# Will this change to a Trainium2 kernel pass its check?

The kernel runs 3 model parts in a row (jina, sd15, granite350) on the 8 cores of one Trainium2 chip. It is written with Tile and Bass and kept as a source tree under src/, which a build step joins into one file. The check builds it, runs it in the instruction-level simulator with the race detector on, and compares the outputs with a reference. The source before the change passes.

## The change

~~~diff
--- a/src/common/consts.py
+++ b/src/common/consts.py
@@ -1,6 +1,6 @@
 from types import SimpleNamespace
 import numpy as np
-from concourse import bass, mybir
+from concourse import mybir
 from src.common.arena import F32
 from src.common.section import Section
 ALU = mybir.AluOpType
@@ -8,40 +8,29 @@
     r = arena.consts
     c = SimpleNamespace()
     c.eye, c.ones = r.place("eye", [128, 128]), r.place("ones", [128, 128])
-    c.ramp = r.place("ramp", [128, 128], F32)
-    c.shift = r.place("shift", [128, 2], F32)
-    c.shift_row, c.own_row = r.place("shift_row", [1, 2], F32), r.place("own_row", [1, 5])
+    c.slope_row = r.place("slope_row", [1, 3])
     c.eps = {e: r.place(f"eps{e}", [128, 1], F32) for e in (1e-05, 1e-06)}
-    c.raw = [r.place(f"vec_raw{i}", [128, 128]) for i in range(2)]
-    c.vec = [r.place(f"vec{i}", [128, 128], F32) for i in range(2)]
+    c.raw = [r.place(f"vec_raw{i}", [128, 128]) for i in range(3)]
+    c.vec = [r.place(f"vec{i}", [128, n], F32) for i, n in enumerate((8, 128, 128))]
     return c
-def load_own(k):
-    c = k.const
-    shift = k.nc.inline_tensor(np.array([[0.0, 1.0], [-1.0, 0.0]], np.float32), name="parity_table")
-    k.stream.load("load_own", [
-        (c.shift_row, c.shift_row[:], shift[bass.ds(k.parity, 1), :]), (c.own_row, c.own_row[:, 0:3], k.ins["jina_slope"][:].unsqueeze(0)),
-    ])
-def spread_own(k, bank):
+def spread_slopes(k, bank):
     c, slope = k.const, k.jina.slope
-    with Section(k, "own", c.shift_row, c.own_row, c.ones, c.shift, slope, bank) as s:
-        d = s.dve(k.dve.tensor_copy(out=c.own_row[:, 3:5], in_=c.shift_row[:]))
-        k.pe.wait_ge(s.DVE, d)
-        n = s.pe(k.pe.matmul(bank[:, 0:5], lhsT=c.ones[0:1, :], rhs=c.own_row[:], start=True, stop=True))
+    with Section(k, "slopes", c.slope_row, c.ones, slope, bank) as s:
+        n = s.pe(k.pe.matmul(bank[:, 0:3], lhsT=c.ones[0:1, :], rhs=c.slope_row[:], start=True, stop=True))
         k.dve.wait_ge(s.PE, n)
         s.dve(k.dve.tensor_scalar(out=slope[:], in0=bank[:, 0:3], scalar1=-1.0, scalar2=None, op0=ALU.mult))
-        s.dve(k.dve.tensor_copy(out=c.shift[:], in_=bank[:, 3:5]))
 def make(k):
-    c = k.const
+    c, ramp = k.const, k.granite.shift
     with Section(k, "consts", *c.eps.values()) as s:
         d = s.dve(k.dve.memset(c.ones[:], 1.0))
         s.out(s.DVE, d, c.ones)
-        n = s.pool(k.pool.iota(c.ramp[:], [[1, 128]], base=0, channel_multiplier=-1, allow_small_or_imprecise_dtypes=True))
+        n = s.pool(k.pool.iota(ramp[:], [[1, 128]], base=0, channel_multiplier=-1, allow_small_or_imprecise_dtypes=True))
         for t in c.raw:
             d = s.dve(k.dve.memset(t[:], 0.0))
             s.out(s.DVE, d, t)
         k.dve.wait_ge(s.POOL, n)
-        d = s.dve(k.dve.tensor_scalar(out=c.eye[:], in0=c.ramp[:], scalar1=0.0, scalar2=None, op0=ALU.is_equal))
-        s.out(s.DVE, d, c.eye, c.ramp)
+        d = s.dve(k.dve.tensor_scalar(out=c.eye[:], in0=ramp[:], scalar1=0.0, scalar2=None, op0=ALU.is_equal))
+        s.out(s.DVE, d, c.eye, ramp)
         for e, t in c.eps.items():
             s.dve(k.dve.memset(t[:], e))
 
--- a/src/common/vectors.py
+++ b/src/common/vectors.py
@@ -1,9 +1,9 @@
 from src.common import mm
 from src.common.section import Section
 REPEATED = ("granite350_cos", "granite350_sin")
-def table(early, late):
+def table(*tiles):
     rows = {}
-    for tile, layer in enumerate((early, late)):
+    for tile, layer in enumerate(tiles):
         at = 0
         for name, widths in layer:
             rows[name] = (tile, at, widths)
@@ -27,9 +27,10 @@
 def make(k, tile, bank):
     c = k.const
     with Section(k, "vectors", c.raw[tile], c.eye, c.vec[tile], bank) as s:
-        n = s.pe(mm.turn(k, bank[:, 0:128], c.raw[tile][:], c.eye[:]))
+        cols = c.vec[tile].shape[1]
+        n = s.pe(mm.turn(k, bank[:, 0:cols], c.raw[tile][:], c.eye[:, 0:cols]))
         k.act.wait_ge(s.PE, n)
-        s.act(k.act.copy(out=c.vec[tile][:], in_=bank[:, 0:128]))
+        s.act(k.act.copy(out=c.vec[tile][:], in_=bank[:, 0:cols]))
 def tile_of(k, name):
     return k.const.vec[k.vec_rows[name][0]]
 def column(k, name, i=0, rows=128):
--- a/src/granite/keys.py
+++ b/src/granite/keys.py
@@ -30,7 +30,7 @@
 def rotation(k):
     t, c = k.granite, k.const
     cos, sin = (vectors.column(k, f"granite350_{x}") for x in ("cos", "sin"))
-    with Section(k, "g_rotation", t.rot, t.shift, t.q2, c.eye, c.vec[1]) as s:
+    with Section(k, "g_rotation", t.rot, t.shift, t.q2, c.eye, c.vec[2]) as s:
         d = s.dve(k.dve.tensor_scalar(out=t.shift[:], in0=t.shift[:], scalar1=sin, scalar2=None, op0=ALU.mult))
         k.dve.wait_ge(s.DVE, d)
         s.dve(k.dve.scalar_tensor_tensor(out=t.rot[:], in0=c.eye[:], scalar=cos, in1=t.shift[:], op0=ALU.mult, op1=ALU.add))
--- a/src/jina/attend.py
+++ b/src/jina/attend.py
@@ -4,17 +4,17 @@
 from src.common.section import Section
 ACT, ALU = mybir.ActivationFunctionType, mybir.AluOpType
 def gaps(k):
-    t, shift = k.jina, k.const.shift
-    with Section(k, "j_gaps", t.gap, shift) as s:
-        n = s.pool(k.pool.iota(t.gap[:], [[0, 2], [2, 640]], base=-512, channel_multiplier=-2, allow_small_or_imprecise_dtypes=True))
+    t = k.jina
+    with Section(k, "j_gaps", t.gap) as s:
+        n = s.pool(k.pool.iota(t.gap[:], [[1, 3], [2, 640]], base=-513, channel_multiplier=-2, allow_small_or_imprecise_dtypes=True))
         k.act.wait_ge(s.POOL, n)
-        for i in range(2):
-            s.act(k.act.activation(out=t.gap[:, i, :], in_=t.gap[:, i, :], func=ACT.Abs, bias=shift[:, i : i + 1]))
+        s.act(k.act.activation(out=t.gap[:], in_=t.gap[:], func=ACT.Abs))
 def biases(k):
     t = k.jina
+    gap = t.gap[:, bass.ds(1 - k.pool_parity, 2), :]
     with Section(k, "j_bias", t.gap, t.slope, *t.bias) as s:
         for c in range(3):
-            s.dve(k.dve.tensor_scalar(out=t.bias[c][:], in0=t.gap[:], scalar1=t.slope[:, c : c + 1], scalar2=None, op0=ALU.mult))
+            s.pool(k.pool.tensor_scalar(out=t.bias[c][:], in0=gap, scalar1=t.slope[:, c : c + 1], scalar2=None, op0=ALU.mult))
 def window(slot):
     return slice(256 - 128 * slot, 640 - 128 * slot)
 def units(p, first):
@@ -24,12 +24,11 @@
     ]
 def scores(k, u, bank):
     t = k.jina
-    rows = slice(64, 128) if u.c == 1 else slice(0, 64)
-    q, key = (t.q_c, t.k_c) if u.c == 2 else (t.q_ab, t.k_ab)
+    q, key = t.q[u.c], t.kq_c if u.c == 2 else t.k_ab
     cols = bass.ds(k.pe_parity * 384 + 128 * u.slot, 128) if u.c == 2 else slice(128 * u.slot, 128 * u.slot + 128)
     with Section(k, "j_scores", q, key, bank) as s:
         for lo, hi in ((0, 512), (512, 768)):
-            last = k.pe.matmul(bank[:, lo:hi], lhsT=q[rows, cols], rhs=key[rows, lo:hi], start=True, stop=True)
+            last = k.pe.matmul(bank[:, lo:hi], lhsT=q[:, cols], rhs=key[:, lo:hi], start=True, stop=True)
         s.pe(last)
 def weigh(k, u, bank):
     t, b = k.jina, u.b
@@ -62,18 +61,18 @@
         s.out(s.PE, n, t.p[b], diag)
 def mix(k, u):
     t, p, pt, half = k.jina, u.p, k.jina.pt[u.d], u.p.part.half
-    bank = k.ps.b6 if u.c == 2 else k.ps.b7
-    rows = slice(64, 128) if u.c == 1 else slice(0, 64)
-    out = bank[0:64, 384:512] if u.c == 2 else bank[rows, 0:128]
+    bank, at, first = ((k.ps.b7, 0, 0), (k.ps.b7, 128, 0), (k.ps.b6, 0, 128))[u.c]
     with Section(k, "j_mix", t.v, bank, *([k.const.vec[0], p.mix] if u.c else [])) as s:
-        n = s.pe(mm.acc(k, out, ((t.v[:, j, 64 * u.c : 64 * u.c + 64], pt[:, 128 * j : 128 * j + 128]) for j in range(6))))
+        v = lambda j: t.v[:, 192 * j + first : 192 * j + first + 128]
+        n = s.pe(mm.acc(k, bank[:, at : at + 128], ((v(j), pt[:, 128 * j : 128 * j + 128]) for j in range(6))))
         s.out(s.PE, n, pt)
         if u.c == 0:
             return
         blocks = 128 // half
         dst = p.mix[:, blocks * u.i : blocks * (u.i + 1), :]
-        split = lambda ap: ap.rearrange("p (s i) -> p s i", i=half)
         k.act.wait_ge(s.PE, n)
-        part, src, rows = (dst[:, :, 0:half], bank[:, 0:128], 128) if u.c == 1 else (dst[0:64, :, half : 2 * half], out, 64)
-        s.act(k.act.activation(out=part, in_=split(src), func=ACT.Identity, bias=vectors.column(k, "jina_b_v", u.c - 1, rows)))
+        low, high = slice(0, 64), slice(64, 128)
+        for rows, col, to, chunk in ((low, 0, 0, 0), (high, 128, 0, 0)) if u.c == 1 else ((low, 0, half, 1),):
+            src = bank[rows, col : col + 128].rearrange("p (s i) -> p s i", i=half)
+            s.act(k.act.activation(out=dst[rows, :, to : to + half], in_=src, func=ACT.Identity, bias=vectors.column(k, "jina_b_v", chunk)[rows]))
 
--- a/src/jina/config.py
+++ b/src/jina/config.py
@@ -9,8 +9,8 @@
     **{f"jina_b_{x}": (ALL,) for x in ("gate", "up")},
     "jina_w_down": (ALL, None),
 }
+HEAD_VECTORS = [(f"jina_b_{x}", (128, 64)) for x in "qkv"]
 VECTORS = [
-    *((f"jina_b_{x}", (128, 64)) for x in "qkv"),
     *((f"jina_{x}", (128,) * 6) for x in ("b_o", "g_a", "b_a", "b_down", "g_m", "b_m")),
     *((f"jina_b_{x}", (128,) * 3) for x in ("gate", "up")),
 ]
--- a/src/jina/load.py
+++ b/src/jina/load.py
@@ -6,6 +6,7 @@
 def keys(k):
     t, (_, _, wk), (_, _, wq) = k.jina, _weight(k, k.jina.wk, "k"), _weight(k, k.jina.wq, "q")
     k.stream.load("j_load_wk", [
+        (k.const.slope_row, k.const.slope_row[:], k.ins["jina_slope"][:].unsqueeze(0)),
         (t.wk, t.wk[:], wk[:, :, 0:128]), (t.wc, t.wc[:, :, 0:64], wk[:, :, 128:192]), (t.wc, t.wc[:, :, 64:128], wq[:, :, 128:192]),
     ], "act")
 def positions(k):
@@ -14,7 +15,7 @@
     k.stream.load("j_load_x", [(t.x[i], t.x[i][:], x[i // 3, i % 3]) for i in range(6)])
 def others(k):
     t, (_, _, wq) = k.jina, _weight(k, k.jina.wq, "q")
-    k.stream.load("j_load_wqv", [(t.wq, t.wq[:], wq[:, :, 0:128]), _weight(k, t.wv, "v")])
+    k.stream.load("j_load_wqv", [_weight(k, t.wv, "v"), (t.wq, t.wq[:], wq[:, :, 0:128])], "act")
 def own(k):
     t, ins = k.jina, k.ins
     loads, at = [], 0
--- a/src/jina/mixer.py
+++ b/src/jina/mixer.py
@@ -7,14 +7,20 @@
 def banks(k, p):
     return (k.ps.P1, k.ps.b6) if p.part.first == 0 else (k.ps.P0, k.ps.b5)
 def own_rows(k):
-    t, bank, eye = k.jina, k.ps.P1, k.const.eye
-    with Section(k, "j_own", t.xo, t.xo_t, bank, eye, k.const.vec[0]) as s:
-        for m in range(TILES):
-            last = mm.turn(k, bank[:, 128 * m : 128 * m + 96], t.xo[:, 128 * m : 128 * m + 128], eye[0:96, 0:96])
-        n = s.pe(last)
-        k.dve.wait_ge(s.PE, n)
-        view = bank[:, 0:768].rearrange("p (m r) -> p m r", m=TILES)[:, :, 0:96]
-        s.dve(k.dve.tensor_tensor(out=t.xo_t[:], in0=view, in1=vectors.columns(k, "jina_b_o", TILES, 96), op=ALU.add))
+    t, bank, eye = k.jina, k.ps.b6, k.const.eye
+    with Section(k, "j_own", t.xo, t.xo_t, bank, eye, k.const.vec[1]) as s:
+        for half in range(2):
+            if half:
+                k.pe.wait_ge(s.DVE, d)
+            for m in range(3):
+                at = 128 * (3 * half + m)
+                last = mm.turn(k, bank[:, 96 * m : 96 * m + 96], t.xo[:, at : at + 128], eye[0:96, 0:96])
+            n = s.pe(last)
+            k.dve.wait_ge(s.PE, n)
+            tiles = slice(3 * half, 3 * half + 3)
+            d = s.dve(k.dve.tensor_tensor(
+                out=t.xo_t[:, tiles], in0=bank[:, 0:288].rearrange("p (m r) -> p m r", m=3), in1=vectors.columns(k, "jina_b_o", TILES, 96)[:, tiles], op=ALU.add
+            ))
 def _added(k, s, p, n, base):
     rows = p.part.rows
     view = banks(k, p)[0][:, 0 : TILES * rows].rearrange("p (m r) -> p m r", m=TILES)
@@ -40,7 +46,7 @@
         gain=f"jina_g_{x}", bias=f"jina_b_{x}", eps=EPS, outs=outs,
     )
 def add_bias(k, p):
-    with Section(k, "j_bias_down", p.x1, k.const.vec[0]) as s:
+    with Section(k, "j_bias_down", p.x1, k.const.vec[1]) as s:
         s.dve(k.dve.tensor_tensor(out=p.x1[:], in0=p.x1[:], in1=vectors.columns(k, "jina_b_down", TILES, p.part.rows), op=ALU.add))
 def total(k, p):
     wide, _ = banks(k, p)
--- a/src/jina/plan.py
+++ b/src/jina/plan.py
@@ -12,6 +12,7 @@
     for p in (t.crit, t.rest):
         _rows(p, r)
         _feed(p, r)
+    t.gap = arena.region("jina_rows", t.crit.scratch).place("j_gap", [128, 3, 640], F32)
     t.xo = r.place("j_xo", [96, D])
     t.xo_t = r.place("j_xo_t", [128, TILES, 96], F32)
     t.y_s = r.place("s_y", [32, 640])
@@ -21,18 +22,13 @@
     t.x_t = r.place("j_x_t", [128, TILES, D])
     t.wk, t.wq, t.wc = (r.place(f"j_w{x}", [128, TILES, 128]) for x in "kqc")
     t.wv = r.place("j_wv", [128, TILES, 192])
-    at = r.used
-    t.gap = r.place("j_gap", [128, 2, 640], F32)
-    after, r.used = r.used, at
-    third = r.place("j_s2", [128, D], F32), r.place("j_p2", [128, D])
-    r.used = after
     t.slope = r.place("j_slope", [128, 3], F32)
     t.bias = [r.place(f"j_bias{c}", [128, 2, 640], F32) for c in range(3)]
-    t.k_ab, t.k_c = r.place("j_k_ab", [128, D]), r.place("j_k_c", [64, D])
-    t.q_ab, t.q_c = r.place("j_q_ab", [128, 384]), r.place("j_q_c", [64, D])
-    t.v = r.place("j_v", [128, 6, 192])
-    t.s = [*(r.place(f"j_s{i}", [128, D], F32) for i in range(2)), third[0]]
-    t.p = [*(r.place(f"j_p{i}", [128, D]) for i in range(2)), third[1]]
+    t.k_ab, t.kq_c = r.place("j_k_ab", [128, D]), r.place("j_kq_c", [128, D])
+    t.q = [r.place("j_q_a", [128, 384]), r.place("j_q_b", [128, 384]), r.place("j_q_c", [128, D])]
+    t.v = r.place("j_v", [128, 6 * 192 + 64])
+    t.s = [r.place(f"j_s{i}", [128, D], F32) for i in range(3)]
+    t.p = [r.place(f"j_p{i}", [128, D]) for i in range(3)]
     t.pt = [r.place(f"j_pt{i}", [128, D]) for i in range(2)]
     t.diag = [r.place(f"j_diag{i}", [128, 128]) for i in range(2)]
     t.low, t.sum, t.inv = ([r.place(f"j_{x}{i}", [128, 1], F32) for i in range(3)] for x in ("low", "sum", "inv"))
--- a/src/jina/qkv.py
+++ b/src/jina/qkv.py
@@ -2,62 +2,65 @@
 from src.common import mm, vectors
 from src.common.section import Section
 ACT, ALU = mybir.ActivationFunctionType, mybir.AluOpType
-def turn(k):
-    t = k.jina
-    with Section(k, "j_turn_x", *t.x, t.x_t, k.const.eye, k.ps.P0, k.ps.P1) as s:
-        _turn(k, s)
-def keys(k):
-    t = k.jina
-    with Section(k, "j_keys", t.x_t, t.wk, k.ps.P0) as s:
-        s.pe(_features(k, k.ps.P0, t.wk))
 def project(k):
+    t, ps, c = k.jina, k.ps, k.const
+    used = (*t.x, t.x_t, t.wk, t.wq, t.wc, t.wv, t.k_ab, t.kq_c, *t.q, t.v, c.eye, c.vec[0], ps.P0, ps.P1, ps.b4, ps.b5, ps.b6, ps.b7)
+    with Section(k, "j_qkv", *used) as s:
+        left = _turn(k, s, 0, None)
+        for i in range(6):
+            turned = left
+            if i < 5:
+                left = _turn(k, s, i + 1, turned)
+            else:
+                k.pe.wait_ge(s.ACT, turned[0])
+                k.pe.wait_ge(s.DVE, turned[1])
+            n = _block(k, s, i)
+            if i == 1 or i == 3:
+                k.act.wait_ge(s.PE, n)
+                s.act(k.act.copy(out=t.v[:, 192 * (i - 1) : 192 * (i + 1)], in_=(ps.b6 if i == 1 else ps.b7)[:, 0:384]))
+            if i == 3:
+                _leave(k, s, n, 0, 512)
+        mine = bass.ds(k.pe_parity * 384, 384)
+        q = s.pe(mm.acc(k, ps.b4[:, 0:384], ((t.wq[:, f, :], t.x_t[:, f, mine]) for f in range(6))))
+        _leave(k, s, n, 512, 768)
+        third = s.total[s.ACT]
+        s.act(k.act.copy(out=t.v[:, 960:1152], in_=ps.P1[:, 768:960]))
+        bias = lambda i, rows: vectors.column(k, "jina_b_q", i)[rows]
+        k.dve.wait_ge(s.PE, q)
+        for h, rows in enumerate((slice(0, 64), slice(64, 128))):
+            s.dve(k.dve.tensor_scalar(out=t.q[h][rows, :], in0=ps.b4[rows, 0:384], scalar1=bias(0, rows), scalar2=0.125, op0=ALU.add, op1=ALU.mult))
+        s.dve(k.dve.tensor_copy(out=t.v[:, 768:960], in_=ps.P0[:, 768:960]))
+        k.dve.wait_ge(s.ACT, third + 1)
+        s.dve(k.dve.tensor_scalar(out=t.q[2][0:64, :], in0=ps.P1[64:128, 0:768], scalar1=bias(1, slice(0, 64)), scalar2=0.125, op0=ALU.add, op1=ALU.mult))
+def _turn(k, s, i, left):
     t, ps = k.jina, k.ps
-    used = (t.x_t, t.wq, t.wc, t.k_ab, t.k_c, t.q_ab, t.q_c, k.const.vec[0], ps.P0, ps.P1, ps.b4)
-    with Section(k, "j_qkv", *used) as s:
-        _project(k, s)
-def _turn(k, s):
-    t, free = k.jina, []
-    for i in range(6):
-        bank = (k.ps.P0, k.ps.P1)[i % 2]
-        if i >= 2:
-            k.pe.wait_ge(*free[i - 2])
-        for f in range(6):
-            last = mm.turn(k, bank[:, 128 * f : 128 * f + 128], t.x[i][:, 128 * f : 128 * f + 128], k.const.eye[:])
+    if left:
+        k.pe.wait_ge(s.ACT, left[0])
+        k.pe.wait_ge(s.DVE, left[1])
+    at = slice(128 * i, 128 * i + 128)
+    for bank, first, count in ((ps.b4, 0, 4), (ps.b5, 4, 2)):
+        for f in range(count):
+            last = mm.turn(k, bank[:, 128 * f : 128 * f + 128], t.x[i][:, 128 * (first + f) : 128 * (first + f) + 128], k.const.eye[:])
         n = s.pe(last)
-        dst, src = t.x_t[:, :, 128 * i : 128 * i + 128], bank[:, 0:768].rearrange("p (f r) -> p f r", f=6)
-        if i % 2:
+        src = bank[:, 0 : 128 * count].rearrange("p (f r) -> p f r", f=count)
+        if first == 0:
             k.act.wait_ge(s.PE, n)
-            free.append((s.ACT, s.act(k.act.copy(out=dst, in_=src))))
+            a = s.act(k.act.copy(out=t.x_t[:, 0:4, at], in_=src))
         else:
             k.dve.wait_ge(s.PE, n)
-            free.append((s.DVE, s.dve(k.dve.tensor_copy(out=dst, in_=src))))
-def _features(k, ps, w):
-    t = k.jina
-    for a, b in ((0, 512), (512, 768)):
-        last = mm.acc(k, ps[:, a:b], ((w[:, f, :], t.x_t[:, f, a:b]) for f in range(6)))
-    return last
-def _project(k, s):
+            d = s.dve(k.dve.tensor_copy(out=t.x_t[:, 4:6, at], in_=src))
+    return a, d
+def _block(k, s, i):
     t, ps = k.jina, k.ps
-    col = lambda name, i, rows: vectors.column(k, name, i, rows)
-    s.dve(k.dve.tensor_scalar(out=t.k_ab[:], in0=ps.P0[:, 0:768], scalar1=col("jina_b_k", 0, 128), scalar2=None, op0=ALU.add))
-    mine = bass.ds(k.pe_parity * 384, 384)
-    n = s.pe(mm.acc(k, ps.b4[:, 0:384], ((t.wq[:, f, :], t.x_t[:, f, mine]) for f in range(6))))
+    at = slice(128 * i, 128 * i + 128)
+    for bank, w in ((ps.P0, t.wk), (ps.P1, t.wc)):
+        mm.acc(k, bank[:, at], ((w[:, f, :], t.x_t[:, f, at]) for f in range(6)))
+    bank, first = ((ps.b6, 0), (ps.b6, 192), (ps.b7, 0), (ps.b7, 192), (ps.P0, 768), (ps.P1, 768))[i]
+    return s.pe(mm.acc(k, bank[:, first : first + 192], ((t.x_t[:, f, at], t.wv[:, f, :]) for f in range(6))))
+def _leave(k, s, n, lo, hi):
+    t, ps = k.jina, k.ps
     k.dve.wait_ge(s.PE, n)
-    s.dve(k.dve.tensor_scalar(out=t.q_ab[:], in0=ps.b4[:, 0:384], scalar1=col("jina_b_q", 0, 128), scalar2=0.125, op0=ALU.add, op1=ALU.mult))
-    n = s.pe(_features(k, ps.P1, t.wc))
+    s.dve(k.dve.tensor_scalar(out=t.k_ab[:, lo:hi], in0=ps.P0[:, lo:hi], scalar1=vectors.column(k, "jina_b_k", 0), scalar2=None, op0=ALU.add))
     k.act.wait_ge(s.PE, n)
-    s.act(k.act.activation(out=t.k_c[:], in_=ps.P1[0:64, 0:768], func=ACT.Identity, bias=col("jina_b_k", 1, 64)))
-    k.dve.wait_ge(s.PE, n)
-    s.dve(k.dve.tensor_scalar(out=t.q_c[:], in0=ps.P1[64:128, 0:768], scalar1=col("jina_b_q", 1, 64), scalar2=0.125, op0=ALU.add, op1=ALU.mult))
-def values(k):
-    t, ps = k.jina, k.ps
-    banks = (ps.b6, ps.b7, ps.b5)
-    with Section(k, "j_values", t.x_t, t.wv, t.v, *banks) as s:
-        for i, bank in enumerate(banks):
-            for j in range(2):
-                block = slice(128 * (2 * i + j), 128 * (2 * i + j) + 128)
-                last = mm.acc(k, bank[:, 192 * j : 192 * j + 192], ((t.x_t[:, f, block], t.wv[:, f, :]) for f in range(6)))
-            n = s.pe(last)
-            k.act.wait_ge(s.PE, n)
-            s.act(k.act.copy(out=t.v[:, 2 * i : 2 * i + 2, :].rearrange("p a c -> p (a c)"), in_=bank[:, 0:384]))
+    s.act(k.act.activation(out=t.kq_c[:, lo:hi], in_=ps.P1[:, lo:hi], func=ACT.Identity, bias=vectors.column(k, "jina_b_k", 1)))
 
--- a/src/schedule.py
+++ b/src/schedule.py
@@ -28,7 +28,7 @@
     k.jina = j_plan.place(k.arena)
     k.sd15 = s_plan.place(k.arena, k.jina)
     k.granite = g_plan.place(k.arena, k.jina)
-    k.vec_rows = vectors.table(jina.VECTORS, sd15.VECTORS + granite.VECTORS)
+    k.vec_rows = vectors.table(jina.HEAD_VECTORS, jina.VECTORS, sd15.VECTORS + granite.VECTORS)
     with tc.manual_schedule():
         _begin(k)
         _jina(k)
@@ -41,36 +41,31 @@
 def _begin(k):
     name = lambda layer: [n for n, _ in layer]
     t, ps = k.jina, k.ps
+    k.pe_parity, k.pool_parity = (e.snap(e.partition_id() & 1) for e in (k.pe, k.pool))
     j_load.keys(k)
+    j_load.positions(k)
     consts.make(k)
-    k.dve.memset(k.sd15.wcq[:, :, 640:688], 0.0)
-    k.dve.memset(t.wo_c[64:128], 0.0)
+    vectors.load(k, name(jina.HEAD_VECTORS), "act")
+    j_load.others(k)
+    for view in (t.q[0][64:128], t.q[1][0:64], t.q[2][64:128], t.v[:, 1152:1216], t.wo_c[64:128], k.sd15.wcq[:, :, 640:688]):
+        k.dve.memset(view, 0.0)
     for p in (t.crit, t.rest):
         k.dve.memset(p.mix[:], 0.0)
-    k.pe_parity = k.pe.snap(k.pe.partition_id() & 1)
-    j_load.positions(k)
+    j_attend.gaps(k)
+    ffn.table(k, ffn.LOGS)
+    vectors.load(k, name(jina.VECTORS), "sp")
     k.pid = k.sp.partition_id()
-    k.parity = k.sp.snap(k.pid & 1)
-    consts.load_own(k)
-    j_load.others(k)
-    vectors.load(k, name(jina.VECTORS)[:3], "act")
-    ffn.table(k, ffn.LOGS)
-    warm(k, ps.b7, 4)
-    vectors.load(k, name(jina.VECTORS)[3:], "sp")
-    j_qkv.turn(k)
-    j_qkv.keys(k)
-    consts.spread_own(k, ps.b6)
-    j_attend.gaps(k)
-    vectors.make(k, 0, ps.b7)
     j_load.own(k)
     s_load.memory(k)
     s_load.own(k, None)
     vectors.load(k, name(sd15.VECTORS + granite.VECTORS), "sp")
     g_keys.shift_table(k)
     s_load.cross(k, None)
+    consts.spread_slopes(k, ps.b6)
+    vectors.make(k, 0, ps.b7)
+    j_attend.biases(k)
     j_qkv.project(k)
-    j_attend.biases(k)
-    j_mixer.own_rows(k)
+    vectors.make(k, 1, ps.b7)
 def _keys(k):
     next(k.keys)
 def _drip(k, n):
@@ -86,8 +81,8 @@
             j_attend.scores(k, u[n + 1], pair[(n + 1) % 2])
         if n < 9:
             j_attend.weigh(k, u[n], pair[n % 2])
-        if n == 0:
-            j_qkv.values(k)
+        if n == 1:
+            j_mixer.own_rows(k)
         if n == 7:
             g_load.past_keys(k, 0, token.drop(k))
         if 1 <= n < 10:
@@ -117,7 +112,7 @@
     exchange.scatter(k, crit.sums[:], crit.all[:])
     s_memory.make(k)
     exchange.gather(k, k.sd15.cross[:], k.sd15.pack[:], "side")
-    vectors.make(k, 1, ps.b4)
+    vectors.make(k, 2, ps.b4)
     j_mixer.total(k, crit)
     g_load.queries(k, 0, token.drop(k))
     _norm(k, j_mixer.job(k, crit, "m"), lambda: warm(k, ps.P1, 3, 512))
--- a/src/sd15/cross.py
+++ b/src/sd15/cross.py
@@ -21,7 +21,7 @@
     )
 def add_bias(k, name):
     t = k.sd15
-    with Section(k, "s_bias", t.x, k.const.vec[1]) as s:
+    with Section(k, "s_bias", t.x, k.const.vec[2]) as s:
         s.dve(k.dve.tensor_tensor(out=t.x[:], in0=t.x[:], in1=vectors.columns(k, name, TILES, ROWS), op=ALU.add))
 def total(k):
     t, bank = k.sd15, k.ps.P1
--- a/src/sd15/own.py
+++ b/src/sd15/own.py
@@ -13,7 +13,7 @@
     )
 def residual(k, y0):
     t = k.sd15
-    with Section(k, "s_residual", y0, t.x, k.const.vec[1]) as s:
+    with Section(k, "s_residual", y0, t.x, k.const.vec[2]) as s:
         s.dve(k.dve.tensor_tensor(out=t.x[:], in0=y0[:, 0:TILES, :], in1=vectors.columns(k, "sd15_b_o", TILES, ROWS), op=ALU.add))
 def _every(k):
     return k.sd15.all[:, :, 0 : TILES * ROWS].rearrange("p r (m i) -> p m r i", m=TILES)
~~~

## Review

The diff reorders _begin in src/schedule.py, puts the j_load_wqv load on the "act" queue, places j_gap in crit.scratch and splits the vectors into three tiles. This read of src/schedule.py is to find which steps stand before and after the changed ones, and which helper names lead to the tiles' other users.

~~~text
$ cat -n src/schedule.py | sed -n '1,80p'
1	from src.common import consts, exchange, ffn, norm, rows_out, token, vectors
2	from src.common.ctx import Ctx
3	from src.common.warm import warm
4	from src.granite import attend as g_attend
5	from src.granite import config as granite
6	from src.granite import feed as g_feed
7	from src.granite import keys as g_keys
8	from src.granite import load as g_load
9	from src.granite import plan as g_plan
10	from src.granite import project as g_project
11	from src.jina import attend as j_attend
12	from src.jina import config as jina
13	from src.jina import load as j_load
14	from src.jina import mixer as j_mixer
15	from src.jina import plan as j_plan
16	from src.jina import qkv as j_qkv
17	from src.sd15 import config as sd15
18	from src.sd15 import cross as s_cross
19	from src.sd15 import feed as s_feed
20	from src.sd15 import load as s_load
21	from src.sd15 import memory as s_memory
22	from src.sd15 import own as s_own
23	from src.sd15 import plan as s_plan
24	FLAT = "p m r -> p (m r)"
25	def run(tc, ins, outs):
26	    k = Ctx(tc, ins, outs)
27	    k.const = consts.place(k.arena)
28	    k.jina = j_plan.place(k.arena)
29	    k.sd15 = s_plan.place(k.arena, k.jina)
30	    k.granite = g_plan.place(k.arena, k.jina)
31	    k.vec_rows = vectors.table(jina.VECTORS, sd15.VECTORS + granite.VECTORS)
32	    with tc.manual_schedule():
33	        _begin(k)
34	        _jina(k)
35	        _sd15(k)
36	        _granite(k)
37	def _norm(k, job, gap):
38	    norm.center(k, job)
39	    gap()
40	    norm.finish(k, job)
41	def _begin(k):
42	    name = lambda layer: [n for n, _ in layer]
43	    t, ps = k.jina, k.ps
44	    j_load.keys(k)
45	    consts.make(k)
46	    k.dve.memset(k.sd15.wcq[:, :, 640:688], 0.0)
47	    k.dve.memset(t.wo_c[64:128], 0.0)
48	    for p in (t.crit, t.rest):
49	        k.dve.memset(p.mix[:], 0.0)
50	    k.pe_parity = k.pe.snap(k.pe.partition_id() & 1)
51	    j_load.positions(k)
52	    k.pid = k.sp.partition_id()
53	    k.parity = k.sp.snap(k.pid & 1)
54	    consts.load_own(k)
55	    j_load.others(k)
56	    vectors.load(k, name(jina.VECTORS)[:3], "act")
57	    ffn.table(k, ffn.LOGS)
58	    warm(k, ps.b7, 4)
59	    vectors.load(k, name(jina.VECTORS)[3:], "sp")
60	    j_qkv.turn(k)
61	    j_qkv.keys(k)
62	    consts.spread_own(k, ps.b6)
63	    j_attend.gaps(k)
64	    vectors.make(k, 0, ps.b7)
65	    j_load.own(k)
66	    s_load.memory(k)
67	    s_load.own(k, None)
68	    vectors.load(k, name(sd15.VECTORS + granite.VECTORS), "sp")
69	    g_keys.shift_table(k)
70	    s_load.cross(k, None)
71	    j_qkv.project(k)
72	    j_attend.biases(k)
73	    j_mixer.own_rows(k)
74	def _keys(k):
75	    next(k.keys)
76	def _drip(k, n):
77	    for _ in range(n):
78	        next(k.drip, None)
79	def _attention(k):
80	    crit, rest = k.jina.crit, k.jina.rest
~~~

The lines show make, load_own and the vector loads in order, and vectors.load is called with names per layer. The diff gives vectors.table three tiles and vec[0] eight columns. Read src/common/vectors.py whole: how many raw rows does each layer take, and can columns reach past eight?

~~~text
$ cat -n src/common/vectors.py | sed -n '1,50p'
1	from src.common import mm
2	from src.common.section import Section
3	REPEATED = ("granite350_cos", "granite350_sin")
4	def table(early, late):
5	    rows = {}
6	    for tile, layer in enumerate((early, late)):
7	        at = 0
8	        for name, widths in layer:
9	            rows[name] = (tile, at, widths)
10	            at += len(widths)
11	        assert at <= 128, at
12	    return rows
13	def load(k, names, queue):
14	    loads = []
15	    for name in names:
16	        tile, at, widths = k.vec_rows[name]
17	        raw, src, done = k.const.raw[tile], k.ins[name], 0
18	        if name in REPEATED:
19	            loads.append((raw, raw[at : at + 1, :].rearrange("a (i w) -> a i w", w=32), src[:, :].unsqueeze(1).to_broadcast([1, 4, 32])))
20	        elif len(set(widths)) == 1:
21	            loads.append((raw, raw[at : at + len(widths), 0 : widths[0]], src[:].rearrange("(a w) -> a w", w=widths[0])))
22	        else:
23	            for i, w in enumerate(widths):
24	                loads.append((raw, raw[at + i : at + i + 1, 0:w], src[done : done + w].unsqueeze(0)))
25	                done += w
26	    k.stream.load("load_vectors", loads, queue)
27	def make(k, tile, bank):
28	    c = k.const
29	    with Section(k, "vectors", c.raw[tile], c.eye, c.vec[tile], bank) as s:
30	        n = s.pe(mm.turn(k, bank[:, 0:128], c.raw[tile][:], c.eye[:]))
31	        k.act.wait_ge(s.PE, n)
32	        s.act(k.act.copy(out=c.vec[tile][:], in_=bank[:, 0:128]))
33	def tile_of(k, name):
34	    return k.const.vec[k.vec_rows[name][0]]
35	def column(k, name, i=0, rows=128):
36	    tile, at, _ = k.vec_rows[name]
37	    return k.const.vec[tile][0:rows, at + i : at + i + 1]
38	def columns(k, name, count, n):
39	    tile, at, _ = k.vec_rows[name]
40	    return k.const.vec[tile][:, at : at + count].unsqueeze(2).to_broadcast([128, count, n])
~~~

The diff places j_gap in the region jina_rows at t.crit.scratch and the schedule lines show j_plan.place called before s_plan and g_plan. Read src/jina/plan.py whole: which tiles lie in crit.scratch, and which placement order sets the bytes of the rows, feed and gap tiles?

~~~text
$ cat -n src/jina/plan.py | sed -n '1,80p'
1	from types import SimpleNamespace
2	from src.common.arena import F32
3	from src.jina.config import CRIT, D, HIDDEN, REST, TILES
4	def place(arena):
5	    t = SimpleNamespace(crit=SimpleNamespace(part=CRIT), rest=SimpleNamespace(part=REST))
6	    _attention(t, arena.region("jina_attn"))
7	    w = arena.region("jina_weights")
8	    t.wo_ab, t.wo_c = (w.place(f"j_wo_{x}", [128, 4, D]) for x in ("ab", "c"))
9	    t.w_gate, t.w_up = (w.place(f"j_w_{x}", [128, TILES, HIDDEN]) for x in ("gate", "up"))
10	    t.w_down = w.place("j_w_down", [128, HIDDEN // 128, D])
11	    r = arena.region("jina_rows")
12	    for p in (t.crit, t.rest):
13	        _rows(p, r)
14	        _feed(p, r)
15	    t.xo = r.place("j_xo", [96, D])
16	    t.xo_t = r.place("j_xo_t", [128, TILES, 96], F32)
17	    t.y_s = r.place("s_y", [32, 640])
18	    return t
19	def _attention(t, r):
20	    t.x = [r.place(f"j_x{i}", [128, D]) for i in range(6)]
21	    t.x_t = r.place("j_x_t", [128, TILES, D])
22	    t.wk, t.wq, t.wc = (r.place(f"j_w{x}", [128, TILES, 128]) for x in "kqc")
23	    t.wv = r.place("j_wv", [128, TILES, 192])
24	    at = r.used
25	    t.gap = r.place("j_gap", [128, 2, 640], F32)
26	    after, r.used = r.used, at
27	    third = r.place("j_s2", [128, D], F32), r.place("j_p2", [128, D])
28	    r.used = after
29	    t.slope = r.place("j_slope", [128, 3], F32)
30	    t.bias = [r.place(f"j_bias{c}", [128, 2, 640], F32) for c in range(3)]
31	    t.k_ab, t.k_c = r.place("j_k_ab", [128, D]), r.place("j_k_c", [64, D])
32	    t.q_ab, t.q_c = r.place("j_q_ab", [128, 384]), r.place("j_q_c", [64, D])
33	    t.v = r.place("j_v", [128, 6, 192])
34	    t.s = [*(r.place(f"j_s{i}", [128, D], F32) for i in range(2)), third[0]]
35	    t.p = [*(r.place(f"j_p{i}", [128, D]) for i in range(2)), third[1]]
36	    t.pt = [r.place(f"j_pt{i}", [128, D]) for i in range(2)]
37	    t.diag = [r.place(f"j_diag{i}", [128, 128]) for i in range(2)]
38	    t.low, t.sum, t.inv = ([r.place(f"j_{x}{i}", [128, 1], F32) for i in range(3)] for x in ("low", "sum", "inv"))
39	def _rows(p, r):
40	    n, rows = p.part.name, p.part.rows
41	    p.mix = r.place(f"j_mix_{n}", [128, 8, rows])
42	    p.mix_in = r.place(f"j_mix_in_{n}", [128, 8, rows])
43	    p.x1 = r.place(f"j_x1_{n}", [128, TILES, rows], F32)
44	    p.x1_b = r.place(f"j_x1_b_{n}", [128, TILES, rows])
45	    p.all = r.place(f"j_all_{n}", [128, 8, TILES * rows])
46	    p.sums = r.place(f"j_sums_{n}", [128, 8, TILES * rows])
47	    p.y_t = r.place(f"j_y_t_{n}", [128, TILES, rows])
48	    p.y = r.place(f"j_y_{n}", [rows, D])
49	    p.z, p.c, p.w = (r.place(f"j_{x}_{n}", [128, TILES, rows], F32) for x in "zcw")
50	    p.z_b, p.q = (r.place(f"j_{x}_{n}", [128, TILES, rows]) for x in ("z_b", "q"))
51	    p.r = r.place(f"j_r_{n}", [128, 2, rows], F32)
52	def _feed(p, r):
53	    n, rows = p.part.name, p.part.count
54	    p.scratch = r.used
55	    p.big = [[r.place(f"j_f{i}{j}_{n}", [128, rows], F32) for i in range(3)] for j in range(2 if rows == 256 else 1)]
56	    p.hid = [r.place(f"j_hid{m}_{n}", [128, rows]) for m in range(3)]
~~~

Vectors lines show rows 0 to 5 of raw[0] for q, k and v, and plan.py shows crit.scratch holds big and hid; the crit count is not shown. This grep over src asks which lines use scratch, arena regions, vec by index, the renamed or dropped names, and the crit part's sizes.

~~~text
$ grep -rnE '\.vec\[|tile_of|scratch|region\(|const\.(shift|ramp|own_row|raw)|k\.parity|k_c\b|q_c\b|q_ab|CRIT|Part\(|def turn|\.count\b' src
src/schedule.py:53:    k.parity = k.sp.snap(k.pid & 1)
src/common/mm.py:6:def turn(k, out, src, eye):
src/common/norm.py:11:    with Section(k, "center", *j.src, t.c, t.w, t.q, j.bank, k.const.ones, vectors.tile_of(k, j.gain)) as s:
src/common/norm.py:30:    with Section(k, "finish", t.w, t.q, t.r, t.c, j.bank, k.const.ones, k.const.eps[j.eps], vectors.tile_of(k, j.bias)) as s:
src/common/norm.py:43:    with Section(k, "rms", *j.src, t.w, t.q, t.r, j.bank, k.const.ones, k.const.eps[j.eps], vectors.tile_of(k, j.gain)) as s:
src/common/arena.py:46:        self.consts, self.tokens = self.region("const"), self.region("tokens")
src/common/arena.py:47:    def region(self, name, skip=0):
src/common/rows_out.py:4:def turn(k, y_t, y, tiles, rows, bank):
src/common/consts.py:22:        (c.shift_row, c.shift_row[:], shift[bass.ds(k.parity, 1), :]), (c.own_row, c.own_row[:, 0:3], k.ins["jina_slope"][:].unsqueeze(0)),
src/common/vectors.py:17:        raw, src, done = k.const.raw[tile], k.ins[name], 0
src/common/vectors.py:29:    with Section(k, "vectors", c.raw[tile], c.eye, c.vec[tile], bank) as s:
src/common/vectors.py:32:        s.act(k.act.copy(out=c.vec[tile][:], in_=bank[:, 0:128]))
src/common/vectors.py:33:def tile_of(k, name):
src/common/vectors.py:34:    return k.const.vec[k.vec_rows[name][0]]
src/common/vectors.py:37:    return k.const.vec[tile][0:rows, at + i : at + i + 1]
src/common/vectors.py:40:    return k.const.vec[tile][:, at : at + count].unsqueeze(2).to_broadcast([128, count, n])
src/common/ffn.py:12:    return (net.every, net.gate, net.up, *tmp.values(), *(net.hid[m] for m in tiles), *([vectors.tile_of(k, f"{net.name}_b_up")] if gelu else []))
src/common/ffn.py:111:    with Section(k, "ffn_gate", g, q, u, vectors.tile_of(k, f"{net.name}_b_gate"), k.ps.b4) as s:
src/common/ffn.py:114:    with Section(k, "ffn_up", *net.tmp[m % len(net.tmp)], net.hid[m], vectors.tile_of(k, f"{net.name}_b_up"), k.ps.b5) as s:
src/jina/config.py:19:        self.name, self.first, self.count, self.slots = name, first, count, slots
src/jina/config.py:21:CRIT = Part("crit", 0, 256, (0,))
src/jina/config.py:22:REST = Part("rest", 256, 512, (1, 2))
src/jina/plan.py:3:from src.jina.config import CRIT, D, HIDDEN, REST, TILES
src/jina/plan.py:5:    t = SimpleNamespace(crit=SimpleNamespace(part=CRIT), rest=SimpleNamespace(part=REST))
src/jina/plan.py:6:    _attention(t, arena.region("jina_attn"))
src/jina/plan.py:7:    w = arena.region("jina_weights")
src/jina/plan.py:11:    r = arena.region("jina_rows")
src/jina/plan.py:31:    t.k_ab, t.k_c = r.place("j_k_ab", [128, D]), r.place("j_k_c", [64, D])
src/jina/plan.py:32:    t.q_ab, t.q_c = r.place("j_q_ab", [128, 384]), r.place("j_q_c", [64, D])
src/jina/plan.py:53:    n, rows = p.part.name, p.part.count
src/jina/plan.py:54:    p.scratch = r.used
src/jina/mixer.py:11:    with Section(k, "j_own", t.xo, t.xo_t, bank, eye, k.const.vec[0]) as s:
src/jina/mixer.py:43:    with Section(k, "j_bias_down", p.x1, k.const.vec[0]) as s:
src/jina/attend.py:7:    t, shift = k.jina, k.const.shift
src/jina/attend.py:28:    q, key = (t.q_c, t.k_c) if u.c == 2 else (t.q_ab, t.k_ab)
src/jina/attend.py:52:def turn(k, u):
src/jina/attend.py:68:    with Section(k, "j_mix", t.v, bank, *([k.const.vec[0], p.mix] if u.c else [])) as s:
src/jina/load.py:22:        rows = ins["jina_x"][p.first : p.first + p.count, :].rearrange("(r i two) f -> r two i f", r=8, two=2)
src/jina/qkv.py:5:def turn(k):
src/jina/qkv.py:15:    used = (t.x_t, t.wq, t.wc, t.k_ab, t.k_c, t.q_ab, t.q_c, k.const.vec[0], ps.P0, ps.P1, ps.b4)
(57 lines in all)
~~~

The grep shows CRIT counts 256, so big is 6 × 256 × 4 = 6144 bytes and hid 3 × 256 × 2 = 1536 if the default type has two bytes; j_gap is 3 × 640 × 4 = 7680. The next read asks in src/common/arena.py how regions are placed, sized and guarded when tiles share bytes.

~~~text
$ cat -n src/common/arena.py | sed -n '1,80p'
1	from types import SimpleNamespace
2	from concourse import mybir
3	F32, BF16 = mybir.dt.float32, mybir.dt.bfloat16
4	SIZE = 212768
5	BANK = 512
6	KB = 1024
7	MAP = {
8	    "const": (0, 6),
9	    "jina_weights": (6, 27),
10	    "granite_feed": (6, 12),
11	    "tokens": (33, 0.25),
12	    "jina_rows": (33.25, 59.75),
13	    "jina_attn": (93, 66),
14	    "sd15_rows": (93, 6.25),
15	    "granite_past": (99.25, 16),
16	    "granite_wq": (119, 16),
17	    "granite_wo": (135, 16),
18	    "granite_wkv": (151, 8),
19	    "sd15_weights": (159, 31),
20	    "granite_values": (159, 16),
21	    "granite_rows": (176, 13),
22	    "granite_rotation": (206, 1.75),
23	    "granite_keys": (190, 16),
24	}
25	class Region:
26	    def __init__(self, arena, start, size):
27	        self.arena, self.start, self.size, self.used = arena, start, size, 0
28	    def place(self, name, shape, dtype=BF16):
29	        nbytes = 4 if dtype == F32 else 2
30	        for n in shape[1:]:
31	            nbytes *= n
32	        at = self.used
33	        self.used = -(-(at + nbytes) // 32) * 32
34	        assert self.used <= self.size, f"{name}: {self.used} bytes, the region has {self.size}"
35	        return self.arena.nc.alloc_sbuf_tensor_at(name, list(shape), dtype, offset=self.arena.base + self.start + at)
36	class Arena:
37	    def __init__(self, nc):
38	        self.nc = nc
39	        self.base = -(-nc.sbuf_base // 32) * 32
40	        nc.alloc_sbuf_tensor("arena", [128, SIZE], mybir.dt.uint8)
41	        self.ps = SimpleNamespace()
42	        for i in range(2):
43	            setattr(self.ps, f"P{i}", nc.alloc_psum_tensor(f"P{i}", [128, 2 * BANK], F32))
44	        for i in range(4, 8):
45	            setattr(self.ps, f"b{i}", nc.alloc_psum_tensor(f"b{i}", [128, BANK], F32))
46	        self.consts, self.tokens = self.region("const"), self.region("tokens")
47	    def region(self, name, skip=0):
48	        start, size = (int(n * KB) for n in MAP[name])
49	        assert start + size <= SIZE, name
50	        return Region(self, start + skip, size - skip)
~~~

The schedule was read only to line 80, while the diff moves own_rows to n == 1 on ps.b6 and removes values at n == 0. This read of lines 76 to 135 of src/schedule.py asks which banks, loads and token drops stand around own_rows, mix and scores in _attention.

~~~text
$ cat -n src/schedule.py | sed -n '76,135p'
76	def _drip(k, n):
77	    for _ in range(n):
78	        next(k.drip, None)
79	def _attention(k):
80	    crit, rest = k.jina.crit, k.jina.rest
81	    u = j_attend.units(crit, 0) + j_attend.units(rest, 3)
82	    pair = (k.ps.P0, k.ps.P1)
83	    j_attend.scores(k, u[0], pair[0])
84	    for n in range(11):
85	        if n < 8:
86	            j_attend.scores(k, u[n + 1], pair[(n + 1) % 2])
87	        if n < 9:
88	            j_attend.weigh(k, u[n], pair[n % 2])
89	        if n == 0:
90	            j_qkv.values(k)
91	        if n == 7:
92	            g_load.past_keys(k, 0, token.drop(k))
93	        if 1 <= n < 10:
94	            j_attend.invert(k, u[n - 1])
95	            j_attend.turn(k, u[n - 1])
96	        if n >= 2:
97	            j_attend.mix(k, u[n - 2])
98	        if n == 4:
99	            exchange.scatter(k, crit.mix_in[:], crit.mix[:])
100	def _jina(k):
101	    t, ps = k.jina, k.ps
102	    crit, rest = t.crit, t.rest
103	    k.keys = g_keys.drip(k)
104	    _attention(k)
105	    j_mixer.project(k, crit)
106	    _norm(k, j_mixer.job(k, crit, "a"), lambda: warm(k, ps.P1, 3, 512))
107	    exchange.gather(k, crit.all[:], crit.x1_b[:].rearrange(FLAT))
108	    exchange.scatter(k, rest.mix_in[:], rest.mix[:], "side")
109	    ffn.table(k, ffn.TANH)
110	    j_mixer.add_bias(k, crit)
111	    warm(k, ps.P0, 8)
112	    there = token.new(k)
113	    banks = (ps.b7[:], 0), (ps.P1[:, 0:512], 0), (ps.P1[:, 512:1024], 1)
114	    ffn.whole(k, j_mixer.net(k, crit), (ps.P1, ps.b6, ps.b7), banks, there)
115	    s_load.feed(k, there)
116	    ffn.table(k, ffn.LOGS)
117	    exchange.scatter(k, crit.sums[:], crit.all[:])
118	    s_memory.make(k)
119	    exchange.gather(k, k.sd15.cross[:], k.sd15.pack[:], "side")
120	    vectors.make(k, 1, ps.b4)
121	    j_mixer.total(k, crit)
122	    g_load.queries(k, 0, token.drop(k))
123	    _norm(k, j_mixer.job(k, crit, "m"), lambda: warm(k, ps.P1, 3, 512))
124	def _sd15(k):
125	    t, ps, rest, crit = k.sd15, k.ps, k.jina.rest, k.jina.crit
126	    every, sums = t.all[:, :, 0:160], t.sums[:, :, 0:160]
127	    turn = lambda: _keys(k)
128	    drip = lambda n: lambda: _drip(k, n)
129	    _norm(k, s_own.first_job(k, crit.y_t), turn)
130	    exchange.gather(k, every, t.h[:].rearrange(FLAT))
131	    turn()
132	    j_mixer.project(k, rest)
133	    norm.layer(k, j_mixer.job(k, rest, "a"))
134	    exchange.gather(k, rest.all[:], rest.x1_b[:].rearrange(FLAT), "side")
135	    s_own.residual(k, crit.y_t)
~~~

arena.py places tiles at raw offsets and asserts sizes but not overlaps, and _attention shows the loop that own_rows moves into; the earlier grep stopped before the granite and sd15 lines. This grep asks in src/sd15 which tiles take bytes in jina_rows at a scratch offset, and which loads or memsets name them.

~~~text
$ grep -rnE 'scratch|region\(|place\(|stream\.load|memset|^def |\bwait_ge\(k|k\.stream' src/sd15
src/sd15/cross.py:8:def _added(k, s, y, n):
src/sd15/cross.py:16:def job(k, x):
src/sd15/cross.py:22:def add_bias(k, name):
src/sd15/cross.py:26:def total(k):
src/sd15/cross.py:30:def _head(ap, h):
src/sd15/cross.py:32:def scores(k):
src/sd15/cross.py:49:def values(k):
src/sd15/cross.py:64:def project(k):
src/sd15/feed.py:8:def net(k):
src/sd15/feed.py:15:def total(k):
src/sd15/plan.py:4:def place(arena, jina):
src/sd15/plan.py:6:    w = arena.region("sd15_weights")
src/sd15/plan.py:7:    t.wcq = w.place("s_wcq", [128, TILES, D + 48])
src/sd15/plan.py:8:    t.wco = w.place("s_wco", [WIDTH, HEADS, D])
src/sd15/plan.py:9:    t.wq, t.wk, t.wv = (w.place(f"s_w{x}", [128, TILES, WIDTH]) for x in "qkv")
src/sd15/plan.py:10:    t.wo = w.place("s_wo", [WIDTH, D])
src/sd15/plan.py:11:    t.w_gate, t.w_up = (w.place(f"s_w_{x}", [128, TILES, 320]) for x in ("gate", "up"))
src/sd15/plan.py:12:    t.w_down = w.place("s_w_down", [128, 3, D])
src/sd15/plan.py:13:    m = arena.region("jina_rows", jina.rest.scratch)
src/sd15/plan.py:14:    t.mem, t.mem_t = m.place("s_mem", [128, 768]), m.place("s_mem_t", [128, 6, 128])
src/sd15/plan.py:15:    t.wck, t.wcv = (m.place(f"s_wc{x}", [128, 6, WIDTH]) for x in "kv")
src/sd15/plan.py:16:    t.pack = m.place("s_pack", [128, MEM + WIDTH])
src/sd15/plan.py:17:    t.cross = arena.consts.place("s_cross", [128, 8, MEM + WIDTH])
src/sd15/plan.py:18:    _rows(t, arena.region("sd15_rows"))
src/sd15/plan.py:19:    _attention(t, arena.region("jina_rows", jina.crit.scratch))
src/sd15/plan.py:21:def _attention(t, r):
src/sd15/plan.py:22:    t.qk, t.v_t = r.place("s_qk", [WIDTH, 2 * KEYS]), r.place("s_v_t", [WIDTH, KEYS])
src/sd15/plan.py:23:    t.v = r.place("s_v", [128, 2, WIDTH])
src/sd15/plan.py:24:    t.p, t.pt = r.place("s_p", [128, 2, KEYS]), r.place("s_pt", [128, 2, KEYS])
src/sd15/plan.py:25:    t.mix = r.place("s_mix", [WIDTH, KEYS])
src/sd15/plan.py:26:def _rows(t, r):
src/sd15/plan.py:27:    t.x = r.place("s_x", [128, TILES, ROWS], F32)
src/sd15/plan.py:28:    t.c, t.w = (r.place(f"s_{x}", [128, TILES, ROWS], F32) for x in "cw")
src/sd15/plan.py:29:    t.h, t.q, t.z_b, t.y_t = (r.place(f"s_{x}", [128, TILES, ROWS]) for x in ("h", "q", "z_b", "y_t"))
src/sd15/plan.py:30:    t.r = r.place("s_r", [128, 2, ROWS], F32)
src/sd15/plan.py:31:    t.diag = [r.place(f"s_diag{i}", [128, 128]) for i in range(2)]
src/sd15/plan.py:32:    t.low, t.neg, t.sum, t.inv = (r.place(f"s_{x}", [128, 2], F32) for x in ("low", "neg", "sum", "inv"))
src/sd15/plan.py:33:    t.cross_q, t.cross_mix = (r.place(f"s_cross_{x}", [WIDTH, HEADS * ROWS]) for x in ("q", "mix"))
src/sd15/memory.py:4:def make(k):
src/sd15/memory.py:7:        z = s.dve(k.dve.memset(t.pack[:], 0.0))
(54 lines in all)
~~~

The same truncation hid src/granite, where the diff reuses granite.shift as the ramp of consts.make. This grep asks which granite tiles are placed where, which regions use scratch, and which lines write or read shift, rot and q2.

~~~text
$ grep -rnE 'scratch|region\(|stream\.load|t\.shift|\.iota|def shift_table|"g_shift|shift =|q2 =|t\.rot\b|vec\[' src/granite
src/granite/project.py:20:    used = (t.h, t.wq, t.wk, t.wv, t.qkv, t.rot, t.q2, t.k_new, t.v_new, t.prod, ps.P1, ps.b6)
src/granite/project.py:29:        n = s.pe(k.pe.matmul(two[:, 0 : 8 * B], lhsT=t.rot[:], rhs=t.qkv[:, 0:8, :], start=True, stop=True))
src/granite/project.py:30:        m = s.pe(k.pe.matmul(ps.b6[:, 0 : 10 * B], lhsT=t.rot[:], rhs=t.qkv[:, 0:10, :], start=True, stop=True))
src/granite/plan.py:6:    t.wq = arena.region("granite_wq").place("g_wq", [128, TILES, D])
src/granite/plan.py:7:    w = arena.region("granite_wkv")
src/granite/plan.py:9:    f = arena.region("granite_feed")
src/granite/plan.py:12:    past, keys, values = (arena.region(f"granite_{x}") for x in ("past", "keys", "values"))
src/granite/plan.py:17:    t.wo = arena.region("granite_wo").place("g_wo", [128, TILES, D])
src/granite/plan.py:18:    r = arena.region("granite_rotation")
src/granite/plan.py:19:    t.rot, t.shift = r.place("g_rot", [128, 128]), r.place("g_shift", [128, 128], F32)
src/granite/plan.py:20:    t.q2 = r.place("g_q2", [128, 2, B, HEADS])
src/granite/plan.py:21:    _rows(t, arena.region("granite_rows"))
src/granite/load.py:11:    k.stream.load("g_load_keys", _past(k, "k", k.granite.past)[2 * half : 2 * half + 2], after=after)
src/granite/load.py:13:    k.stream.load("g_load_values", _past(k, "v", k.granite.values)[first:last], after=after)
src/granite/load.py:17:    k.stream.load("g_load_wq", blocks(w, dst, src)[2 * half : 2 * half + 2], after=after)
src/granite/load.py:21:    k.stream.load("g_load_w", [load for x in names for load in blocks(*_weight(k, tensors[x], x))], after=after)
src/granite/keys.py:24:def shift_table(k):
src/granite/keys.py:25:    shift = np.zeros((128, 128), np.float32)
src/granite/keys.py:29:    k.stream.load("g_load_shift", [(k.granite.shift, k.granite.shift[:], table[:, :])])
src/granite/keys.py:33:    with Section(k, "g_rotation", t.rot, t.shift, t.q2, c.eye, c.vec[1]) as s:
src/granite/keys.py:34:        d = s.dve(k.dve.tensor_scalar(out=t.shift[:], in0=t.shift[:], scalar1=sin, scalar2=None, op0=ALU.mult))
src/granite/keys.py:36:        s.dve(k.dve.scalar_tensor_tensor(out=t.rot[:], in0=c.eye[:], scalar=cos, in1=t.shift[:], op0=ALU.mult, op1=ALU.add))
~~~

The sd15 list shows _attention also at crit.scratch and memory tiles at rest.scratch; shift sits in granite_rotation, with a stream load. The truncated list left open whether dropped names are used elsewhere. This grep asks for remaining users of parity, ramp, shift, vec by index, how mm.turn multiplies, and where Section and Stream live.

~~~text
$ grep -rnE 'k\.parity|(c|const)\.(ramp|shift|own_row)\b|vec\[[0-9]|return k\.pe\.|pe\.transpose|snap\(|class |jina\.(k_c|q_c|q_ab)|t\.(gap|third)\b|def (claim|load|out|wait)|k\.pid\b' src
src/schedule.py:50:    k.pe_parity = k.pe.snap(k.pe.partition_id() & 1)
src/schedule.py:52:    k.pid = k.sp.partition_id()
src/schedule.py:53:    k.parity = k.sp.snap(k.pid & 1)
src/common/mm.py:7:    return k.pe.matmul(out, lhsT=src, rhs=eye, start=True, stop=True)
src/common/section.py:1:class Section:
src/common/section.py:14:    def out(self, sem, count, *tensors):
src/common/ctx.py:3:class Ctx:
src/common/arena.py:25:class Region:
src/common/arena.py:36:class Arena:
src/common/stream.py:5:class Stream:
src/common/stream.py:10:    def load(self, name, loads, queue="sp", after=None):
src/common/consts.py:11:    c.ramp = r.place("ramp", [128, 128], F32)
src/common/consts.py:12:    c.shift = r.place("shift", [128, 2], F32)
src/common/consts.py:13:    c.shift_row, c.own_row = r.place("shift_row", [1, 2], F32), r.place("own_row", [1, 5])
src/common/consts.py:18:def load_own(k):
src/common/consts.py:22:        (c.shift_row, c.shift_row[:], shift[bass.ds(k.parity, 1), :]), (c.own_row, c.own_row[:, 0:3], k.ins["jina_slope"][:].unsqueeze(0)),
src/common/consts.py:26:    with Section(k, "own", c.shift_row, c.own_row, c.ones, c.shift, slope, bank) as s:
src/common/consts.py:27:        d = s.dve(k.dve.tensor_copy(out=c.own_row[:, 3:5], in_=c.shift_row[:]))
src/common/consts.py:29:        n = s.pe(k.pe.matmul(bank[:, 0:5], lhsT=c.ones[0:1, :], rhs=c.own_row[:], start=True, stop=True))
src/common/consts.py:32:        s.dve(k.dve.tensor_copy(out=c.shift[:], in_=bank[:, 3:5]))
src/common/consts.py:38:        n = s.pool(k.pool.iota(c.ramp[:], [[1, 128]], base=0, channel_multiplier=-1, allow_small_or_imprecise_dtypes=True))
src/common/consts.py:43:        d = s.dve(k.dve.tensor_scalar(out=c.eye[:], in0=c.ramp[:], scalar1=0.0, scalar2=None, op0=ALU.is_equal))
src/common/consts.py:44:        s.out(s.DVE, d, c.eye, c.ramp)
src/common/vectors.py:13:def load(k, names, queue):
src/jina/config.py:17:class Part:
src/jina/plan.py:25:    t.gap = r.place("j_gap", [128, 2, 640], F32)
src/jina/mixer.py:11:    with Section(k, "j_own", t.xo, t.xo_t, bank, eye, k.const.vec[0]) as s:
src/jina/mixer.py:43:    with Section(k, "j_bias_down", p.x1, k.const.vec[0]) as s:
src/jina/attend.py:7:    t, shift = k.jina, k.const.shift
src/jina/attend.py:8:    with Section(k, "j_gaps", t.gap, shift) as s:
src/jina/attend.py:9:        n = s.pool(k.pool.iota(t.gap[:], [[0, 2], [2, 640]], base=-512, channel_multiplier=-2, allow_small_or_imprecise_dtypes=True))
src/jina/attend.py:12:            s.act(k.act.activation(out=t.gap[:, i, :], in_=t.gap[:, i, :], func=ACT.Abs, bias=shift[:, i : i + 1]))
src/jina/attend.py:15:    with Section(k, "j_bias", t.gap, t.slope, *t.bias) as s:
src/jina/attend.py:17:            s.dve(k.dve.tensor_scalar(out=t.bias[c][:], in0=t.gap[:], scalar1=t.slope[:, c : c + 1], scalar2=None, op0=ALU.mult))
src/jina/attend.py:68:    with Section(k, "j_mix", t.v, bank, *([k.const.vec[0], p.mix] if u.c else [])) as s:
src/jina/load.py:24:            loads.append((t.xo, t.xo[at : at + p.half, :], rows[bass.ds(k.pid, 1), parity][0]))
src/jina/qkv.py:15:    used = (t.x_t, t.wq, t.wc, t.k_ab, t.k_c, t.q_ab, t.q_c, k.const.vec[0], ps.P0, ps.P1, ps.b4)
src/sd15/cross.py:24:    with Section(k, "s_bias", t.x, k.const.vec[1]) as s:
src/sd15/own.py:16:    with Section(k, "s_residual", y0, t.x, k.const.vec[1]) as s:
src/build.py:43:class Module:
(44 lines in all)
~~~

The diff relies on Section for s.out, s.total, and the tile waits of those moved steps that open one; vectors.py imports it from src/common/section.py. This read asks how s.total counts, since third + 1 in the diff depends on it.

~~~text
$ cat -n src/common/section.py | sed -n '1,70p'
1	class Section:
2	    def __init__(self, k, name, *used):
3	        self.used, self.ended, self.done, self.total = used, [], {}, {}
4	        self.PE, self.ACT, self.DVE, self.POOL = k.sems
5	        self._body = k.tc.tile_critical(name=name, done=self.done)
6	    def __enter__(self):
7	        self._body.__enter__()
8	        return self
9	    def __exit__(self, kind, *rest):
10	        if kind is None:
11	            for sem, n in self.total.items():
12	                self.done.setdefault((sem, n), []).extend(t[:] for t in self.used)
13	        return self._body.__exit__(kind, *rest)
14	    def out(self, sem, count, *tensors):
15	        self.done.setdefault((sem, count), []).extend(t[:] for t in tensors)
16	    def _count(self, sem, inst):
17	        inst.then_inc(sem, 1)
18	        self.total[sem] = self.total.get(sem, 0) + 1
19	        return self.total[sem]
20	    def pe(self, inst):
21	        return self._count(self.PE, inst)
22	    def act(self, inst):
23	        return self._count(self.ACT, inst)
24	    def dve(self, inst):
25	        return self._count(self.DVE, inst)
26	    def pool(self, inst):
27	        return self._count(self.POOL, inst)
~~~

section.py shows that each Section hands tile_critical the tiles and counts of its own increments, and s.total[s.ACT] + 1 is the next ACT count. The printed lines of the grep show pid in src/schedule.py:52-53 and src/jina/load.py:24; the last 4 of its 44 lines are cut off. Open: how does Stream.load order loads on act and sp with raw, slope_row and wqv?

~~~text
$ cat -n src/common/stream.py | sed -n '1,60p'
1	def blocks(tensor, dst, src, width=256):
2	    n = dst.shape[-1]
3	    cut = lambda ap, a: ap[:, a : min(n, a + width)] if len(ap.shape) == 2 else ap[:, :, a : min(n, a + width)]
4	    return [(tensor, cut(dst, a), cut(src, a)) for a in range(0, n, width)]
5	class Stream:
6	    def __init__(self, k):
7	        self.k = k
8	        self.rings = {"sp": [k.tc.alloc_semaphore(f"load_sp{i}") for i in range(10)], "act": [k.tc.alloc_semaphore(f"load_act{i}") for i in range(6)]}
9	        self.turn = {"sp": 0, "act": 0}
10	    def load(self, name, loads, queue="sp", after=None):
11	        ring, done, total, own = self.rings[queue], {}, {}, {}
12	        engine = {"sp": self.k.sp, "act": self.k.act}[queue]
13	        if after is not None:
14	            engine.keepalive_nop([engine.lower_ap(after[:])])
15	        with self.k.tc.tile_critical(name=name, done=done):
16	            for tensor, dst, src in loads:
17	                if tensor.name not in own:
18	                    own[tensor.name] = ring[self.turn[queue] % len(ring)], tensor
19	                    self.turn[queue] += 1
20	                    sem = own[tensor.name][0]
21	                    if sem in total:
22	                        engine.wait_ge(sem, total[sem])
23	                sem = own[tensor.name][0]
24	                engine.dma_start(out=dst, in_=src).then_inc(sem, 16)
25	                total[sem] = total.get(sem, 0) + 16
26	            last = {}
27	            for sem, tensor in own.values():
28	                last.setdefault(sem, []).append(tensor)
29	            for sem, tensors in last.items():
30	                done[(sem, total[sem])] = [t[:] for t in tensors]
~~~

stream.py gives every loaded tensor one semaphore from a ring of six on act or ten on sp: slope_row, wk, wc, raw[0], wv and wq take the six act ones. Open: biases move from DVE to POOL, mix and own_rows share b6. Do weigh and turn in attend.py list bias and name other banks?

~~~text
$ cat -n src/jina/attend.py | sed -n '12,80p'
12	            s.act(k.act.activation(out=t.gap[:, i, :], in_=t.gap[:, i, :], func=ACT.Abs, bias=shift[:, i : i + 1]))
13	def biases(k):
14	    t = k.jina
15	    with Section(k, "j_bias", t.gap, t.slope, *t.bias) as s:
16	        for c in range(3):
17	            s.dve(k.dve.tensor_scalar(out=t.bias[c][:], in0=t.gap[:], scalar1=t.slope[:, c : c + 1], scalar2=None, op0=ALU.mult))
18	def window(slot):
19	    return slice(256 - 128 * slot, 640 - 128 * slot)
20	def units(p, first):
21	    return [
22	        SimpleNamespace(p=p, i=i, slot=slot, c=c, b=(first + 3 * i + c) % 3, d=(first + 3 * i + c) % 2)
23	        for i, slot in enumerate(p.part.slots) for c in range(3)
24	    ]
25	def scores(k, u, bank):
26	    t = k.jina
27	    rows = slice(64, 128) if u.c == 1 else slice(0, 64)
28	    q, key = (t.q_c, t.k_c) if u.c == 2 else (t.q_ab, t.k_ab)
29	    cols = bass.ds(k.pe_parity * 384 + 128 * u.slot, 128) if u.c == 2 else slice(128 * u.slot, 128 * u.slot + 128)
30	    with Section(k, "j_scores", q, key, bank) as s:
31	        for lo, hi in ((0, 512), (512, 768)):
32	            last = k.pe.matmul(bank[:, lo:hi], lhsT=q[rows, cols], rhs=key[rows, lo:hi], start=True, stop=True)
33	        s.pe(last)
34	def weigh(k, u, bank):
35	    t, b = k.jina, u.b
36	    both = lambda ap: ap.rearrange("p (a j) -> p a j", a=2)
37	    with Section(k, "j_weigh", t.bias[u.c], t.s[b], t.low[b]) as s:
38	        d = s.dve(k.dve.tensor_tensor_reduce(
39	            out=both(t.s[b][:]), in0=both(bank[:, 0:768]), in1=t.bias[u.c][:, :, window(u.slot)],
40	            scale=-1.0, scalar=3.0e38, op0=ALU.add, op1=ALU.min, accum_out=t.low[b][:],
41	        ))
42	        s.out(s.DVE, d, bank)
43	        k.act.wait_ge(s.DVE, d)
44	        a = s.act(k.act.activation(out=t.p[b][:], in_=t.s[b][:], func=ACT.Exp, bias=t.low[b][:], scale=-1.0, accum_out=t.sum[b][:]))
45	        s.out(s.ACT, a, t.p[b], t.sum[b])
46	def invert(k, u):
47	    t, b, diag = k.jina, u.b, k.jina.diag[u.d]
48	    with Section(k, "j_invert", t.sum[b], t.inv[b], diag, k.const.eye) as s:
49	        d = s.dve(k.dve.reciprocal(out=t.inv[b][:], in_=t.sum[b][:]))
50	        k.dve.wait_ge(s.DVE, d)
51	        s.dve(k.dve.tensor_scalar(out=diag[:], in0=k.const.eye[:], scalar1=t.inv[b][:], scalar2=None, op0=ALU.mult))
52	def turn(k, u):
53	    t, b, b4, b5, pt, diag = k.jina, u.b, k.ps.b4, k.ps.b5, k.jina.pt[u.d], k.jina.diag[u.d]
54	    with Section(k, "j_turn", pt) as s:
55	        at = lambda j: slice(128 * j, 128 * j + 128)
56	        for bank, first, count in ((b4, 0, 4), (b5, 4, 2)):
57	            for j in range(count):
58	                last = mm.turn(k, bank[:, at(j)], t.p[b][:, at(first + j)], diag[:])
59	            n = s.pe(last)
60	            k.act.wait_ge(s.PE, n)
61	            s.out(s.ACT, s.act(k.act.copy(out=pt[:, 128 * first : 128 * (first + count)], in_=bank[:, 0 : 128 * count])), bank)
62	        s.out(s.PE, n, t.p[b], diag)
63	def mix(k, u):
64	    t, p, pt, half = k.jina, u.p, k.jina.pt[u.d], u.p.part.half
65	    bank = k.ps.b6 if u.c == 2 else k.ps.b7
66	    rows = slice(64, 128) if u.c == 1 else slice(0, 64)
67	    out = bank[0:64, 384:512] if u.c == 2 else bank[rows, 0:128]
68	    with Section(k, "j_mix", t.v, bank, *([k.const.vec[0], p.mix] if u.c else [])) as s:
69	        n = s.pe(mm.acc(k, out, ((t.v[:, j, 64 * u.c : 64 * u.c + 64], pt[:, 128 * j : 128 * j + 128]) for j in range(6))))
70	        s.out(s.PE, n, pt)
71	        if u.c == 0:
72	            return
73	        blocks = 128 // half
74	        dst = p.mix[:, blocks * u.i : blocks * (u.i + 1), :]
75	        split = lambda ap: ap.rearrange("p (s i) -> p s i", i=half)
76	        k.act.wait_ge(s.PE, n)
77	        part, src, rows = (dst[:, :, 0:half], bank[:, 0:128], 128) if u.c == 1 else (dst[0:64, :, half : 2 * half], out, 64)
78	        s.act(k.act.activation(out=part, in_=split(src), func=ACT.Identity, bias=vectors.column(k, "jina_b_v", u.c - 1, rows)))
~~~

The last result shows that weigh lists t.bias[u.c] in its Section and that turn names b4 and b5, so b6 is free of turn. Tile's dependency code, src/jina/load.py and src/common/token.py stayed unread. The question now is whether the changed kernel passes as the closed hazards suggest.

## Verdict

1. The change fuses jina's projections, moves biases from DVE to POOL, puts j_gap in crit.scratch, splits vectors and zero-pads heads.
2. Bytes: j_gap needs 3 × 640 × 4 = 7680. Crit's big and hid take 6 × 256 × 4 + 3 × 256 × 2 = 7680 (plan.py:55-56, config.py:21), so the gap stops before the rest part.
3. Bias: j_bias moves to POOL. It and weigh (attend.py:37) both list the bias tiles, so Tile likely inserts the POOL wait; later writers of big likely follow through weigh.
4. Parity: base -513 with planes 1 and 2 for parity 0, or 0 and 1 for parity 1, gives the old shifts 0, 1 and -1, 0 (consts.py:20).
5. Vectors: q, k and v fill six of eight columns; mm.py:7 is a plain matmul, so eight columns of eye suffice.
6. Banks: turn uses b4 and b5 (attend.py:53); own_rows and mix list b6 in their Sections. In j_qkv, P0 and P1 are read below 512 while PE writes above it, a different 512-column bank (arena.py:43).
7. Padding: the diff clears the unused halves of q and v's last 64 columns; raw is zeroed.
8. Ramp: s.out names it, so shift's load likely waits for DVE.
9. Open: ring reuse across loads (stream.py:17-24) and support for 1 - k.pool_parity. The first weighs most, but the old sp ring wrapped too, which does not close it. Likely passes.

Forecast: passes.

## The check

~~~text
tile_stack_jina_sd15_granite350.py: 36 modules, 1509 lines
Relative error of output 0 in the simulator: 3.979e-03
Relative error of output 1 in the simulator: 7.113e-03
Relative error of output 2 in the simulator: 7.384e-03
1 passed
~~~

## What the pass rests on

The check of the changed kernel passed with errors below 8e-03. The pipelined j_qkv in the diff moves PE on through b4, b5 and x_t by its own waits. This read of src/jina/qkv.py asks which exact lines hold PE until the DVE copy of b5 is done.

~~~text
$ cat -n src/jina/qkv.py | sed -n '1,66p'
1	from concourse import bass, mybir
2	from src.common import mm, vectors
3	from src.common.section import Section
4	ACT, ALU = mybir.ActivationFunctionType, mybir.AluOpType
5	def project(k):
6	    t, ps, c = k.jina, k.ps, k.const
7	    used = (*t.x, t.x_t, t.wk, t.wq, t.wc, t.wv, t.k_ab, t.kq_c, *t.q, t.v, c.eye, c.vec[0], ps.P0, ps.P1, ps.b4, ps.b5, ps.b6, ps.b7)
8	    with Section(k, "j_qkv", *used) as s:
9	        left = _turn(k, s, 0, None)
10	        for i in range(6):
11	            turned = left
12	            if i < 5:
13	                left = _turn(k, s, i + 1, turned)
14	            else:
15	                k.pe.wait_ge(s.ACT, turned[0])
16	                k.pe.wait_ge(s.DVE, turned[1])
17	            n = _block(k, s, i)
18	            if i == 1 or i == 3:
19	                k.act.wait_ge(s.PE, n)
20	                s.act(k.act.copy(out=t.v[:, 192 * (i - 1) : 192 * (i + 1)], in_=(ps.b6 if i == 1 else ps.b7)[:, 0:384]))
21	            if i == 3:
22	                _leave(k, s, n, 0, 512)
23	        mine = bass.ds(k.pe_parity * 384, 384)
24	        q = s.pe(mm.acc(k, ps.b4[:, 0:384], ((t.wq[:, f, :], t.x_t[:, f, mine]) for f in range(6))))
25	        _leave(k, s, n, 512, 768)
26	        third = s.total[s.ACT]
27	        s.act(k.act.copy(out=t.v[:, 960:1152], in_=ps.P1[:, 768:960]))
28	        bias = lambda i, rows: vectors.column(k, "jina_b_q", i)[rows]
29	        k.dve.wait_ge(s.PE, q)
30	        for h, rows in enumerate((slice(0, 64), slice(64, 128))):
31	            s.dve(k.dve.tensor_scalar(out=t.q[h][rows, :], in0=ps.b4[rows, 0:384], scalar1=bias(0, rows), scalar2=0.125, op0=ALU.add, op1=ALU.mult))
32	        s.dve(k.dve.tensor_copy(out=t.v[:, 768:960], in_=ps.P0[:, 768:960]))
33	        k.dve.wait_ge(s.ACT, third + 1)
34	        s.dve(k.dve.tensor_scalar(out=t.q[2][0:64, :], in0=ps.P1[64:128, 0:768], scalar1=bias(1, slice(0, 64)), scalar2=0.125, op0=ALU.add, op1=ALU.mult))
35	def _turn(k, s, i, left):
36	    t, ps = k.jina, k.ps
37	    if left:
38	        k.pe.wait_ge(s.ACT, left[0])
39	        k.pe.wait_ge(s.DVE, left[1])
40	    at = slice(128 * i, 128 * i + 128)
41	    for bank, first, count in ((ps.b4, 0, 4), (ps.b5, 4, 2)):
42	        for f in range(count):
43	            last = mm.turn(k, bank[:, 128 * f : 128 * f + 128], t.x[i][:, 128 * (first + f) : 128 * (first + f) + 128], k.const.eye[:])
44	        n = s.pe(last)
45	        src = bank[:, 0 : 128 * count].rearrange("p (f r) -> p f r", f=count)
46	        if first == 0:
47	            k.act.wait_ge(s.PE, n)
48	            a = s.act(k.act.copy(out=t.x_t[:, 0:4, at], in_=src))
49	        else:
50	            k.dve.wait_ge(s.PE, n)
51	            d = s.dve(k.dve.tensor_copy(out=t.x_t[:, 4:6, at], in_=src))
52	    return a, d
53	def _block(k, s, i):
54	    t, ps = k.jina, k.ps
55	    at = slice(128 * i, 128 * i + 128)
56	    for bank, w in ((ps.P0, t.wk), (ps.P1, t.wc)):
57	        mm.acc(k, bank[:, at], ((w[:, f, :], t.x_t[:, f, at]) for f in range(6)))
58	    bank, first = ((ps.b6, 0), (ps.b6, 192), (ps.b7, 0), (ps.b7, 192), (ps.P0, 768), (ps.P1, 768))[i]
59	    return s.pe(mm.acc(k, bank[:, first : first + 192], ((t.x_t[:, f, at], t.wv[:, f, :]) for f in range(6))))
60	def _leave(k, s, n, lo, hi):
61	    t, ps = k.jina, k.ps
62	    k.dve.wait_ge(s.PE, n)
63	    s.dve(k.dve.tensor_scalar(out=t.k_ab[:, lo:hi], in0=ps.P0[:, lo:hi], scalar1=vectors.column(k, "jina_b_k", 0), scalar2=None, op0=ALU.add))
64	    k.act.wait_ge(s.PE, n)
65	    s.act(k.act.activation(out=t.kq_c[:, lo:hi], in_=ps.P1[:, lo:hi], func=ACT.Identity, bias=vectors.column(k, "jina_b_k", 1)))
~~~

Lines 38-39 of src/jina/qkv.py hold PE before the next turn until the ACT copy out of b4 and the DVE copy out of b5 are counted; the later block reads x_t under the same two waits. The question for this run is what the check reports when line 39, the DVE wait, is missing.

In src/jina/qkv.py, line 39 makes PE wait for the DVE copy of b5 into t.x_t[:, 4:6] (line 51). It guards two accesses inside one Section: the next turn overwriting b5 (line 43) and the block reading those x_t columns (lines 57 and 59). The wait on ACT covers b4 and x_t[:, 0:4] but gives no order with DVE. Without line 39, PE's writes to b5 have no order with DVE's reads, so the race detector should report a data race, even if the simulated times happen to keep the bytes right.

~~~diff
--- a/src/jina/qkv.py
+++ b/src/jina/qkv.py
@@ -36,7 +36,6 @@
     t, ps = k.jina, k.ps
     if left:
         k.pe.wait_ge(s.ACT, left[0])
-        k.pe.wait_ge(s.DVE, left[1])
     at = slice(128 * i, 128 * i + 128)
     for bank, first, count in ((ps.b4, 0, 4), (ps.b5, 4, 2)):
         for f in range(count):
~~~

The build should succeed and the simulated run should fail with a RaceCondition between PE and DVE, on b5 or on j_x_t, in the j_qkv section; likely no deadlock and no out of memory.

~~~text
tile_stack_jina_sd15_granite350.py: 36 modules, 1508 lines
E   concourse.bass_interp.WorkerRaceCondition: Worker process crashed during simulation: 1 (exit code 1), 2 (exit code 1), 3 (exit code 1), 4 (exit code 1), 5 (exit code 1), 6 (exit code 1), 7 (exit code 1), 8 (exit code 1)
E   Worker 1 raised bass_rust.PsumBankConflict: PSUM bank conflict (core 0): PE WRITE(b5) and the earlier DVE READ(b5) both use PSUM bank 5, partitions 0-31, and nothing orders them: the earlier instruction is DVE instruction #17 and engine PE is only synchronized with DVE instructions through #5. Two engines may not access one 2048-byte PSUM bank within the same 32-partition quadrant at the same time, reads included and whether or not their bytes overlap (here partitions 0-127 on DVE and 0-127 on PE): the bank is one single-ported RAM per partition and the hardware does not arbitrate. On trn2 the NEFF runs to completion and NRT reports TRAINIUM_NC_ERROR_TYPE_PSUM_COLLISION (NRT_EXEC_COMPLETED_WITH_ERR, code 1004), a colliding read can return corrupted data and a colliding Activation or DVE write is mostly dropped; measured for every pairing of a PE write, an Activation read or write and a DVE read or write in one block, clean across quadrants and across banks. Order the two with a semaphore wait, or put them on different banks. (neuron-cc's scheduler fences such pairs, in a pass con
E   Prior Instruction I-479 : DVE TensorCopy wait:S[dve_count]>=8 out=[dt.bfloat16@timed_kernel/j_x_t_111_set+3072:[[4608, 128], [768, 2], [1, 128]]] in=[dt.float32@b5_set:[[512, 128], [1, 256]]]  update:S[dve_count]++1 layer=timed_kernel
E   Current Instruction I-487 :  PE Matmult out=[dt.float32@b5_set:[[512, 128], [1, 128]]] in=[dt.bfloat16@timed_kernel/eye_94_set:[[128, 128], [1, 128]], dt.bfloat16@timed_kernel/j_x1_106_set+512:[[768, 128], [1, 128]]] start_tensor_calc=True stop_tensor_calc=True tile_size=(128, 128) tile_position=(0, 0)  layer=timed_kernel
E   Prior READ AP: PhysicalAccessPattern(ap=[[512, 128], [1, 256]], offset=0, dtype=dt.float32, dynamic_ap_info=None, memref='b5', memsetref='b5_set', shape_register=None, bass_ap=None)
E   Current WRITE AP: PhysicalAccessPattern(ap=[[512, 128], [1, 128]], offset=0, dtype=dt.float32, dynamic_ap_info=None, memref='b5', memsetref='b5_set', shape_register=None, bass_ap=None)
E   Prior Instruction Traceback:
E     File "test_sim_stack_jina_sd15_granite350.py", line 1161, in test_tile_stack_jina_sd15_granite350
E       _rtest()
E     File "test_sim_stack_jina_sd15_granite350.py", line 867, in test_tile_stack_jina_sd15_granite350
E       _ret = tile_stack_jina_sd15_granite350_kernel(tc, ins, outs)
E     File "src/main.py:8, in tile_stack_jina_sd15_granite350_kernel
E       schedule__run(tc, ins, outs)
E     File "src/schedule.py:33, in schedule__run
E       schedule___begin(k)
E     File "src/schedule.py:67, in schedule___begin
E       jina_qkv__project(k)
E     File "src/jina/qkv.py:9, in jina_qkv__project
E       left = jina_qkv___turn(k, s, 0, None)
E     File "src/jina/qkv.py:50, in jina_qkv___turn
E       d = s.dve(k.dve.tensor_copy(out=t.x_t[:, 4:6, at], in_=src))
E   Current Instruction Traceback:
E     File "test_sim_stack_jina_sd15_granite350.py", line 1161, in test_tile_stack_jina_sd15_granite350
E       _rtest()
E     File "test_sim_stack_jina_sd15_granite350.py", line 867, in test_tile_stack_jina_sd15_granite350
E       _ret = tile_stack_jina_sd15_granite350_kernel(tc, ins, outs)
E     File "src/main.py:8, in tile_stack_jina_sd15_granite350_kernel
E       schedule__run(tc, ins, outs)
E     File "src/schedule.py:33, in schedule__run
E       schedule___begin(k)
E     File "src/schedule.py:67, in schedule___begin
E       jina_qkv__project(k)
E     File "src/jina/qkv.py:13, in jina_qkv__project
E       left = jina_qkv___turn(k, s, i + 1, turned)
E     File "src/jina/qkv.py:42, in jina_qkv___turn
E       last = common_mm__turn(k, bank[:, 128 * f : 128 * f + 128], t.x[i][:, 128 * (first + f) : 128 * (first + f) + 128], k.const.eye[:])
E     File "src/common/mm.py:7, in common_mm__turn
E       return k.pe.matmul(out, lhsT=src, rhs=eye, start=True, stop=True)
E   (The other workers' errors are in this exception's `raised`, and on stderr.)
1 failed
~~~

## Why

In src/jina/qkv.py, `_turn` reuses PSUM tiles b4 and b5 for the six blocks of x. Before each turn after the first, PE waits for the ACT copy out of b4 and the DVE copy out of b5. The changed kernel passed; with line 39, the DVE wait, removed, worker 1 raised PsumBankConflict: nothing ordered PE's write to b5 in the second turn after DVE's read of b5 for the first. The reported pair is on b5, so the runs do not isolate the same wait's guard of j_x_t, nor the biases on POOL, the place of j_gap or the reuse of load semaphores.

Before the change and in the version that passed, PE waited for the earlier copy out of a PSUM tile before turning x into it again; without that DVE wait, the run failed on b5.

Read before the verdict: src/schedule.py:1-80, src/common/vectors.py:1-50, src/jina/plan.py:1-80, src/common/arena.py:1-80, src/schedule.py:76-135, src/common/section.py:1-70, src/common/stream.py:1-60, src/jina/attend.py:12-80.
